# Will this change to a Trainium2 kernel pass its check?

The kernel runs 3 model parts in a row (loftr, wavlm, wan) on the 8 cores of one Trainium2 chip. It is written with Tile and Bass and kept as a source tree under src/, which a build step joins into one file. The check builds it, runs it in the instruction-level simulator with the race detector on, and compares the outputs with a reference. The source before the change passes.

## The change

~~~diff
--- a/src/common/exchange.py
+++ b/src/common/exchange.py
@@ -1,7 +1,7 @@
 ALL = [list(range(8))]
 GATHER, SCATTER, ROWS = "R p f -> S p R f", "R p S f -> S p R f", "R (S p) f -> S (R p) f"
-def _sends(tc, pairs, **how):
-    with tc.collective(replica_groups=ALL, shared_outs=[dst for dst, _ in pairs], sems=len(pairs)) as cc:
+def _sends(tc, pairs, stream=None, **how):
+    with tc.collective(replica_groups=ALL, shared_outs=[dst for dst, _ in pairs], sems=len(pairs), stream=stream) as cc:
         incs = [cc.remote_dma_broadcast_einops(dst, src, remote_sem=got, **how) for got, (dst, src) in zip(cc.sems, pairs)]
         for got, inc, (dst, _) in zip(cc.sems, incs, pairs):
             cc.wait_inc(got, inc, acquire=[dst])
@@ -13,5 +13,5 @@
     pool = tc.nc.gpsimd
     gate = pool.keepalive_nop([pool.lower_ap(after)])
     with tc.issue_after(gate.ins):
-        gather(tc, (dst, src), pattern=pattern)
+        _sends(tc, [(dst, src)], stream="quiet", repeat=pattern)
 
--- a/src/schedule.py
+++ b/src/schedule.py
@@ -30,77 +30,76 @@
     y0_all = nc.dram_tensor("y0_all", [8, 80, 768], BF16)
     y1_all = nc.dram_tensor("y1_all", [8, 64, 768], BF16)
     loftr.opening(h, s, k, l, ins)
-    with s.block(h, "stream_loftr"):
-        loftr_front.later_loads(s, l, ins, ("o", "mup"))
+    with s.block(h, "stream_loftr", small=s.late):
+        wan_loads.mem_rows(s, n, ins)
+        wan_loads.cross_columns(s, n, ins)
+        wan_loads.bias_rows(s.late, nc.sync, n, ins)
+        loftr_front.later_loads(s, l, ins, ("o",))
     wavlm.zeros(h, k, w)
     exchange.scatter(tc, (l["l_got"][:, :], l["l_send"][:, :]), pattern=exchange.ROWS)
     loftr.inside(h, k, l)
+    wan.mem_columns(h, k, n)
     with h.section("small_wavlm", [s.late]):
         wavlm_loads.small_loads(h, s.late, nc.scalar, k, w, ins)
     loftr.prefix(h, k, l)
     exchange.scatter(tc, (l["l_pab"][:, :], l["l_pre"][:, :]), pattern=exchange.ROWS)
+    wan.cross_project(h, k, n)
     with h.section("small_wan", [s.late]):
         wan_loads.vector_rows(h, s.late, nc.scalar, k["rows2"], ins)
     with s.block(h, "stream_wavlm", gate=l["l_pab"]):
-        loftr_front.later_loads(s, l, ins, ("mdown",))
+        loftr_front.later_loads(s, l, ins, ("mup", "mdown"))
         wavlm_loads.loads(s, w, ins)
         wan_loads.slot_columns(h, s, n, ins)
+    exchange.quiet_gather(
+        tc, n["n_kv2g"][:, :, :, :, :].rearrange("p t a r c -> p (t a) r c"), flat(n["n_kvs2"], "p t a c -> p (t a) c"),
+        "R p j c -> S p j R c", l["l_pab"][:, :])
     loftr.closing(h, k, l)
     wavlm.vector_table(h, k, w)
     wan.cond(h, k, n)
     wavlm.project(h, s, k, w, l["l_y"], l["l_y"][:, :, 0:NA])
     exchange.gather(tc, (flat(w["w_kg"]), flat3(w["w_ks"])), (w["w_vg"][:, :, :], w["w_vs"][:, :]))
     loftr.rows_out(h, k, l)
-    wan.keep_warm(h, k, 14)
+    wan.cross_keys(h, k, n)
+    wan.keep_warm(h, k, 8)
     wavlm.attention(h, s, k, w, l["l_y"], l["l_y"][:, :, 0:NA])
     with s.block(h, "stream_mod", gate=w["w_vg"], small=s.late):
-        wan_loads.mem_rows(s, n, ins)
-        wavlm_loads.ffn_loads(s, w, ins)
         wan_loads.mod_columns(s, n, ins, 0)
         wan_loads.mod_columns(s, n, ins, 1)
+        wavlm_loads.ffn_loads(s, w, ins)
         wan_loads.late_small(h, s.late, nc.sync, n, ins)
     exchange.gather(tc, *((flat(w[f"w_xg{c}"]), flat3(w[f"w_nb{c}"])) for c in range(2)))
-    wan.mem_columns(h, k, n)
     wan.modulation(h, k, n)
     exchange.gather(tc, (n["n_modg"][:, :].rearrange("p (r c) -> p r c", r=8), n["n_msend"][:, :]))
     exchange.quiet_gather(tc, y0_all[:, :, :], l["l_ynat"][:, :], "R p f -> S R p f", w["w_xg1"][:, :, :, :])
     with s.block(h, "stream_cross", gate=w["w_xg1"]):
-        wan_loads.cross_columns(s, n, ins)
-        wan_loads.square(s, n, ins, "cq", range(0, 1))
+        wan_loads.square(s, n, ins, "cq", range(0, 3))
     wavlm.feed_forward(h, k, w)
     exchange.scatter(tc, *((flat(w[f"w_parts{c}"]), flat(w[f"w_part{c}"])) for c in range(2)))
     wan.spread(h, k, n)
     wan.fold(h, n, range(0, 6))
-    wan.cross_project(h, k, n)
+    wan.keep_warm(h, k, 8)
     with s.block(h, "stream_o", gate=w["w_parts1"]):
-        wan_loads.square(s, n, ins, "cq", range(1, 3))
-        wan_loads.square(s, n, ins, "o", range(0, 1))
+        wan_loads.square(s, n, ins, "o", range(0, 3))
     wavlm.finish(h, k, w)
-    exchange.quiet_gather(
-        tc, n["n_kv2g"][:, :, :, :, :].rearrange("p t a r c -> p (t a) r c"), flat(n["n_kvs2"], "p t a c -> p (t a) c"),
-        "R p j c -> S p j R c", w["w_parts1"][:, :, :, :])
     wan.input_norm(h, k, n, w)
     exchange.gather(tc, (flat(n["n_ng"]), flat3(n["n_wn"])))
     wan.rope_tables(h, k, n)
     with s.block(h, "stream_cq", gate=n["n_ng"]):
         wan_loads.square(s, n, ins, "cq", range(3, 4))
-        wan_loads.square(s, n, ins, "o", range(1, 3))
+        wan_loads.square(s, n, ins, "o", range(3, 4))
+        wan_loads.square(s, n, ins, "co", range(0, 1))
     wan.keep_warm(h, k, 8)
     wan.queries_keys(h, k, n)
     exchange.gather(tc, (n["n_sg"][:, :], n["n_srow"][:, :]), pattern="R p f -> S (R p) f")
     wan.values_rope(h, k, n)
     wan.keep_warm(h, k, 6, bank=5)
     with s.block(h, "stream_co", gate=n["n_sg"]):
-        wan_loads.square(s, n, ins, "o", range(3, 4))
-        wan_loads.square(s, n, ins, "co", range(0, 2))
+        wan_loads.square(s, n, ins, "co", range(1, 4))
     wan.self_attention(h, k, n)
     exchange.scatter(tc, (flat(n["n_recv"]), flat(n["n_send"])))
-    wan.cross_keys(h, k, n)
-    wan.keep_warm(h, k, 8)
+    wan.keep_warm(h, k, 10)
     wan.zeros(h, n)
     wavlm.rows_out(h, k, w)
-    with s.block(h, "stream_last", gate=n["n_recv"]):
-        wan_loads.square(s, n, ins, "co", range(2, 4))
     wan.token_stages(h, k, n, w)
     with s.block(h, "stream_ffn"):
         wan_loads.feed_forward(s, n, ins)
--- a/src/wan/loads.py
+++ b/src/wan/loads.py
@@ -42,15 +42,17 @@
 def feed_forward(s, t, ins):
     s.load(t["n_wup"][:, :, :], weight_view(ins["wan_w_up"]), t["n_wup"])
     s.load(t["n_wdown"][:, :, :], ins["wan_w_down"].rearrange("(k p) n -> p k n", p=112), t["n_wdown"])
+def bias_rows(lane, engine, t, ins):
+    for i, name in enumerate(("b_ck", "b_cv")):
+        lane.up(engine.dma_start(out=t["n_bckv"][0:1, i * 192 : i * 192 + 192], in_=ins["wan_" + name].unsqueeze(0)), 16)
+    lane.holds(t["n_bckv"])
 def late_small(h, lane, engine, t, ins):
     for i, name in enumerate(("b_o", "b_cq", "b_co", "b_down")):
         lane.up(engine.dma_start(out=t["n_bias"][:, i, :], in_=ins["wan_" + name].rearrange("(n p) -> n p", p=128)), 16)
-    for i, name in enumerate(("b_ck", "b_cv")):
-        lane.up(engine.dma_start(out=t["n_bckv"][0:1, i * 192 : i * 192 + 192], in_=ins["wan_" + name].unsqueeze(0)), 16)
     half = h.me(engine) % 2
     for i, name in enumerate(("cos", "sin")):
         src = ins["wan_" + name].rearrange("(a p) d -> p a d", p=128)
         lane.up(engine.dma_start(out=t["n_csn"][:, i * 6 : i * 6 + 4, :], in_=src), 16)
         lane.up(engine.dma_start(out=t["n_csn"][:, i * 6 + 4 : i * 6 + 6, :], in_=src[:, bass.ds(half * 2, 2), :]), 16)
-    lane.holds(t["n_bias"], t["n_bckv"], t["n_csn"])
+    lane.holds(t["n_bias"], t["n_csn"])
 
--- a/src/wan/plan.py
+++ b/src/wan/plan.py
@@ -9,16 +9,16 @@
     *((f"n_hg{c}", [128, 8, 3, 64], BF16, "W1", 36864 + 3072 * c) for c in range(4)),
     *((f"n_part{c}", [128, 8, 3, 64], BF16, "W1", 49152 + 3072 * c) for c in range(4)),
     *((f"n_parts{c}", [128, 8, 3, 64], BF16, "W1", 61440 + 3072 * c) for c in range(4)),
-    ("n_raw", [128, 12, 3, 256], BF16, "WM", 0),
+    ("n_raw", [128, 12, 3, 256], BF16, "W1", 0),
     ("n_wckv", [128, 12, 384], BF16, "WM", 18432),
     ("n_wf", [128, 6, 6, 128], BF16, "WF", 0),
-    ("n_mem", [128, 2, 1536], BF16, "W1", 18432),
-    ("n_memT", [128, 12, 256], BF16, "W1", 24576),
-    ("n_junk", [128, 1536], BF16, "W2", 27648),
+    ("n_mem", [128, 2, 1536], BF16, "W2", 36864),
+    ("n_memT", [128, 12, 256], BF16, "W2", 27648),
+    ("n_junk", [128, 1536], BF16, "AC", 0),
     ("n_junk32", [128, 2, 3, 128], F32, "W2", 30720),
-    ("n_kvs2", [128, 2, 2, 192], BF16, "AC", 23744),
-    ("n_kv2g", [128, 2, 2, 8, 192], BF16, "AC", 0),
-    ("n_k2T", [128, 12, 256], BF16, "AC", 12288),
+    ("n_kvs2", [128, 2, 2, 192], BF16, "AC", 31232),
+    ("n_kv2g", [128, 2, 2, 8, 192], BF16, "WM", 0),
+    ("n_k2T", [128, 12, 256], BF16, "WM", 12288),
     ("n_modg", [128, 72], F32, "CK", 15456),
     ("n_mods", [128, 72], F32, "CK", 15744),
     ("n_sc", [128, 12], BF16, "CK", 16032),
@@ -29,20 +29,20 @@
     ("n_gg", [128, 12], F32, "CK", 16224),
     ("n_r2", [128, 2], F32, "CK", 16288),
     ("n_bias", [12, 4, 128], BF16, "CK", 7264),
-    ("n_bckv", [1, 384], BF16, "CK", 8544),
+    ("n_bckv", [1, 384], BF16, "CK", 5152),
     ("n_wn", [128, 6, 64], BF16, "AC", 29888),
     ("n_ng", [128, 8, 6, 64], BF16, "W2", 18432),
     ("n_csn", [128, 12, 64], BF16, "W1", 64512),
     ("n_dup", [128, 12, 128], BF16, "W2", 24576),
     ("n_cs", [128, 2, 768], BF16, "WM", 24576),
-    ("n_kq", [128, 1792], BF16, "WM", 0),
-    ("n_rot", [128, 1792], BF16, "WM", 3584),
-    ("n_sqr", [128, 2, 512], BF16, "WM", 7168),
-    ("n_t1", [128, 2, 512], BF16, "WM", 9216),
+    ("n_kq", [128, 1792], BF16, "AC", 0),
+    ("n_rot", [128, 1792], BF16, "AC", 3584),
+    ("n_sqr", [128, 2, 512], BF16, "AC", 7168),
+    ("n_t1", [128, 2, 512], BF16, "AC", 9216),
     ("n_t2", [128, 2, 512], BF16, "AC", 33472),
-    ("n_rk", [128, 512], F32, "WM", 11264),
-    ("n_p", [128, 3, 512], BF16, "WM", 13312),
-    ("n_v", [128, 4, 256], BF16, "WM", 16384),
+    ("n_rk", [128, 512], F32, "AC", 11264),
+    ("n_p", [128, 3, 512], BF16, "AC", 13312),
+    ("n_v", [128, 4, 256], BF16, "AC", 16384),
     ("n_pT", [128, 4, 768], BF16, "WM", 18432),
     ("n_srow", [1, 1024], BF16, "AC", 25280),
     ("n_sg", [8, 1024], BF16, "AC", 31424),
@@ -56,18 +56,18 @@
     ("n_x2b", [128, 12, 64], BF16, "W2", 39936),
     ("n_x3", [128, 12, 64], F32, "W2", 41472),
     ("n_x3b", [128, 12, 64], BF16, "W2", 44544),
-    ("n_q2p", [128, 6, 4, 64], BF16, "WM", 0),
-    ("n_p2", [128, 6, 256], BF16, "WM", 3072),
-    ("n_pT2", [128, 12, 128], BF16, "WM", 6144),
-    ("n_cmix", [128, 12, 64], BF16, "WM", 9216),
-    ("n_c", [128, 12, 64], F32, "WM", 10752),
-    ("n_sq", [128, 12, 64], BF16, "WM", 13824),
-    ("n_n", [128, 12, 64], BF16, "WM", 15360),
-    *((f"n_h3{c}", [128, 3, 64], BF16, "WM", 16896 + 384 * c) for c in range(4)),
+    ("n_q2p", [128, 6, 4, 64], BF16, "AC", 0),
+    ("n_p2", [128, 6, 256], BF16, "AC", 3072),
+    ("n_pT2", [128, 12, 128], BF16, "AC", 6144),
+    ("n_cmix", [128, 12, 64], BF16, "AC", 9216),
+    ("n_c", [128, 12, 64], F32, "AC", 10752),
+    ("n_sq", [128, 12, 64], BF16, "AC", 13824),
+    ("n_n", [128, 12, 64], BF16, "AC", 15360),
+    *((f"n_h3{c}", [128, 3, 64], BF16, "AC", 16896 + 384 * c) for c in range(4)),
     ("n_rs", [128, 64], F32, "AC", 22528),
     ("n_hid", [112, 5, 512], BF16, "WM", 18432),
-    ("n_y", [128, 12, 64], BF16, "WM", 0),
-    ("n_ynat", [128, 768], BF16, "WM", 3072),
-    ("n_yall", [128, 8, 768], BF16, "AC", 0),
+    ("n_y", [128, 12, 64], BF16, "AC", 0),
+    ("n_ynat", [128, 768], BF16, "AC", 3072),
+    ("n_yall", [128, 8, 768], BF16, "WM", 0),
 ]
 
~~~

## Review

The change moves tiles between WM, W1, W2 and AC, moves loads earlier and adds a stream argument "quiet" to a collective. The order of loads and stages in the schedule decides which tiles are alive together. What does the schedule say before the change, line by line, up to line 80?

~~~text
$ cat -n src/schedule.py | sed -n '1,80p'
1	from src.common import consts, exchange
2	from src.common.arena import Arena, BF16
3	from src.common.lanes import Hands, Lane
4	from src.common.stream import Stream
5	from src.loftr import front as loftr_front
6	from src.loftr import layer as loftr
7	from src.loftr import plan as loftr_plan
8	from src.loftr.config import NA, NB
9	from src.wan import layer as wan
10	from src.wan import loads as wan_loads
11	from src.wan import plan as wan_plan
12	from src.wavlm import layer as wavlm
13	from src.wavlm import plan as wavlm_plan
14	from src.wavlm import qkv as wavlm_loads
15	def flat(t, pattern="p a b c -> p a (b c)"):
16	    return t[:, :, :, :].rearrange(pattern)
17	def flat3(t):
18	    return t[:, :, :].rearrange("p a b -> p (a b)")
19	def run(tc, ins, outs):
20	    nc = tc.nc
21	    arena = Arena(nc)
22	    h = Hands(tc)
23	    s = Stream(tc)
24	    s.small, s.rows, s.late, s.v = (Lane(tc, None, n) for n in ("small", "rows", "late", "v"))
25	    k = arena.plan(consts.ROWS)
26	    l, w, n = arena.plan(loftr_plan.ROWS), arena.plan(wavlm_plan.ROWS), arena.plan(wan_plan.ROWS)
27	    ins = {name: v[:] for name, v in ins.items()}
28	    ins["table"] = nc.inline_tensor(consts.table_data(), name="table_in")[:, :]
29	    ins["percore"] = nc.inline_tensor(consts.per_core_data().reshape(8 * 128, consts.PER_CORE), name="percore_in")[:, :]
30	    y0_all = nc.dram_tensor("y0_all", [8, 80, 768], BF16)
31	    y1_all = nc.dram_tensor("y1_all", [8, 64, 768], BF16)
32	    loftr.opening(h, s, k, l, ins)
33	    with s.block(h, "stream_loftr"):
34	        loftr_front.later_loads(s, l, ins, ("o", "mup"))
35	    wavlm.zeros(h, k, w)
36	    exchange.scatter(tc, (l["l_got"][:, :], l["l_send"][:, :]), pattern=exchange.ROWS)
37	    loftr.inside(h, k, l)
38	    with h.section("small_wavlm", [s.late]):
39	        wavlm_loads.small_loads(h, s.late, nc.scalar, k, w, ins)
40	    loftr.prefix(h, k, l)
41	    exchange.scatter(tc, (l["l_pab"][:, :], l["l_pre"][:, :]), pattern=exchange.ROWS)
42	    with h.section("small_wan", [s.late]):
43	        wan_loads.vector_rows(h, s.late, nc.scalar, k["rows2"], ins)
44	    with s.block(h, "stream_wavlm", gate=l["l_pab"]):
45	        loftr_front.later_loads(s, l, ins, ("mdown",))
46	        wavlm_loads.loads(s, w, ins)
47	        wan_loads.slot_columns(h, s, n, ins)
48	    loftr.closing(h, k, l)
49	    wavlm.vector_table(h, k, w)
50	    wan.cond(h, k, n)
51	    wavlm.project(h, s, k, w, l["l_y"], l["l_y"][:, :, 0:NA])
52	    exchange.gather(tc, (flat(w["w_kg"]), flat3(w["w_ks"])), (w["w_vg"][:, :, :], w["w_vs"][:, :]))
53	    loftr.rows_out(h, k, l)
54	    wan.keep_warm(h, k, 14)
55	    wavlm.attention(h, s, k, w, l["l_y"], l["l_y"][:, :, 0:NA])
56	    with s.block(h, "stream_mod", gate=w["w_vg"], small=s.late):
57	        wan_loads.mem_rows(s, n, ins)
58	        wavlm_loads.ffn_loads(s, w, ins)
59	        wan_loads.mod_columns(s, n, ins, 0)
60	        wan_loads.mod_columns(s, n, ins, 1)
61	        wan_loads.late_small(h, s.late, nc.sync, n, ins)
62	    exchange.gather(tc, *((flat(w[f"w_xg{c}"]), flat3(w[f"w_nb{c}"])) for c in range(2)))
63	    wan.mem_columns(h, k, n)
64	    wan.modulation(h, k, n)
65	    exchange.gather(tc, (n["n_modg"][:, :].rearrange("p (r c) -> p r c", r=8), n["n_msend"][:, :]))
66	    exchange.quiet_gather(tc, y0_all[:, :, :], l["l_ynat"][:, :], "R p f -> S R p f", w["w_xg1"][:, :, :, :])
67	    with s.block(h, "stream_cross", gate=w["w_xg1"]):
68	        wan_loads.cross_columns(s, n, ins)
69	        wan_loads.square(s, n, ins, "cq", range(0, 1))
70	    wavlm.feed_forward(h, k, w)
71	    exchange.scatter(tc, *((flat(w[f"w_parts{c}"]), flat(w[f"w_part{c}"])) for c in range(2)))
72	    wan.spread(h, k, n)
73	    wan.fold(h, n, range(0, 6))
74	    wan.cross_project(h, k, n)
75	    with s.block(h, "stream_o", gate=w["w_parts1"]):
76	        wan_loads.square(s, n, ins, "cq", range(1, 3))
77	        wan_loads.square(s, n, ins, "o", range(0, 1))
78	    wavlm.finish(h, k, w)
79	    exchange.quiet_gather(
80	        tc, n["n_kv2g"][:, :, :, :, :].rearrange("p t a r c -> p (t a) r c"), flat(n["n_kvs2"], "p t a c -> p (t a) c"),
~~~

The diff shows the moved rows of the wan plan. Which rows of the loftr plan place a tile in W1, W2, WM, WF, AC or CK, and at which offset?

~~~text
$ grep -rnE 'BF16, "|F32, "|F32R, "|I32, "' src/loftr
src/loftr/plan.py:3:    ("l_wk", [128, 6, 768], BF16, "W1", 0),
src/loftr/plan.py:4:    ("l_wv", [128, 6, 768], BF16, "W1", 9216),
src/loftr/plan.py:5:    ("l_wq", [128, 6, 768], BF16, "W1", 18432),
src/loftr/plan.py:6:    ("l_wo", [128, 6, 768], BF16, "W1", 27648),
src/loftr/plan.py:7:    ("l_wup", [128, 6, 1536], BF16, "W1", 36864),
src/loftr/plan.py:8:    ("l_wdown", [128, 12, 768], BF16, "W1", 55296),
src/loftr/plan.py:9:    ("l_bias", [12, 5, 128], BF16, "CK", 7264),
src/loftr/plan.py:10:    ("l_bv", [1, 768], BF16, "CK", 8544),
src/loftr/plan.py:11:    ("l_vrows", [128, 128], BF16, "CK", 10080),
src/loftr/plan.py:12:    ("l_xrow", [80, 768], BF16, "AC", 1856),
src/loftr/plan.py:13:    ("l_xT", [128, 6, 80], BF16, "AC", 3392),
src/loftr/plan.py:14:    ("l_c", [128, 6, 80], F32, "AC", 4352),
src/loftr/plan.py:15:    ("l_sq", [128, 6, 80], BF16, "AC", 6272),
src/loftr/plan.py:16:    ("l_rs", [128, 80], F32, "AC", 7232),
src/loftr/plan.py:17:    ("l_n", [128, 6, 80], BF16, "AC", 7552),
src/loftr/plan.py:18:    ("l_h", [128, 6, 80], BF16, "AC", 8512),
src/loftr/plan.py:19:    ("l_kT", [128, 6, 80], BF16, "AC", 9472),
src/loftr/plan.py:20:    ("l_e1", [128, 480], F32, "AC", 10432),
src/loftr/plan.py:21:    ("l_e2", [128, 480], F32, "AC", 12352),
src/loftr/plan.py:22:    ("l_qbd", [128, 6, 2, 80], BF16, "AC", 14272),
src/loftr/plan.py:23:    ("l_v1", [80, 12, 65], BF16, "AC", 16192),
src/loftr/plan.py:24:    ("l_knat", [80, 768], BF16, "AC", 17760),
src/loftr/plan.py:25:    ("l_send", [128, 780], BF16, "AC", 19296),
src/loftr/plan.py:26:    ("l_got", [128, 780], BF16, "AC", 26496),
src/loftr/plan.py:27:    ("l_pre", [128, 780], BF16, "AC", 28064),
src/loftr/plan.py:28:    ("l_pab", [128, 780], BF16, "AC", 29632),
src/loftr/plan.py:29:    ("l_sm", [80, 12, 80], BF16, "AC", 33344),
src/loftr/plan.py:30:    ("l_x1", [128, 6, 80], F32, "AC", 36864),
src/loftr/plan.py:31:    ("l_mix", [80, 768], BF16, "AC", 10432),
src/loftr/plan.py:32:    ("l_mixT", [128, 6, 80], BF16, "AC", 12352),
src/loftr/plan.py:33:    ("l_x1b", [128, 6, 80], BF16, "AC", 17760),
src/loftr/plan.py:34:    ("l_hid", [128, 12, 80], BF16, "AC", 20864),
src/loftr/plan.py:35:    ("l_y", [128, 6, 80], BF16, "AC", 22784),
src/loftr/plan.py:36:    ("l_ynat", [80, 768], BF16, "AC", 23744),
~~~

Which rows of the wavlm plan place a tile in the regions that the change uses, and at which offset?

~~~text
$ grep -rnE 'BF16, "|F32, "|F32R, "|I32, "' src/wavlm
src/wavlm/plan.py:3:    ("w_wk", [128, 6, 768], BF16, "W2", 0),
src/wavlm/plan.py:4:    ("w_wv", [128, 6, 768], BF16, "W2", 9216),
src/wavlm/plan.py:5:    ("w_wq", [128, 6, 768], BF16, "W2", 18432),
src/wavlm/plan.py:6:    ("w_wo", [128, 6, 768], BF16, "W2", 27648),
src/wavlm/plan.py:7:    ("w_wup", [128, 6, 384], BF16, "W2", 36864),
src/wavlm/plan.py:8:    ("w_wdown", [128, 3, 768], BF16, "W2", 41472),
src/wavlm/plan.py:9:    ("w_bias", [6, 5, 128], BF16, "CK", 10336),
src/wavlm/plan.py:10:    ("w_bv", [1, 768], BF16, "CK", 11616),
src/wavlm/plan.py:11:    ("w_mixT", [128, 6, 64], BF16, "CK", 13152),
src/wavlm/plan.py:12:    ("w_vs", [64, 768], BF16, "CK", 13920),
src/wavlm/plan.py:13:    ("w_pos", [128, 6, 256], BF16, "WF", 0),
src/wavlm/plan.py:14:    ("w_qbd", [128, 6, 2, 64], BF16, "WF", 3072),
src/wavlm/plan.py:15:    ("w_vn", [128, 2, 768], BF16, "WF", 4608),
src/wavlm/plan.py:16:    ("w_vg", [64, 8, 768], BF16, "AC", 0),
src/wavlm/plan.py:17:    ("w_kg", [128, 8, 6, 64], BF16, "AC", 12288),
src/wavlm/plan.py:18:    ("w_ks", [128, 6, 64], BF16, "AC", 18432),
src/wavlm/plan.py:19:    ("w_neg", [128, 6], F32, "AC", 19200),
src/wavlm/plan.py:20:    ("w_sum", [128, 6], F32, "AC", 19232),
src/wavlm/plan.py:21:    ("w_x1", [128, 6, 64], F32, "AC", 19456),
src/wavlm/plan.py:22:    ("w_x1b", [128, 6, 64], BF16, "AC", 20992),
src/wavlm/plan.py:23:    ("w_rs", [128, 64], F32, "AC", 21760),
src/wavlm/plan.py:24:    ("w_sq", [128, 6, 64], BF16, "AC", 22016),
src/wavlm/plan.py:25:    ("w_p", [128, 6, 256], BF16, "AC", 25280),
src/wavlm/plan.py:26:    ("w_pT", [128, 12, 128], BF16, "AC", 28352),
src/wavlm/plan.py:27:    ("w_c", [128, 6, 64], F32, "AC", 31424),
src/wavlm/plan.py:28:    ("w_n", [128, 6, 64], F32, "AC", 32960),
src/wavlm/plan.py:29:    *((f"w_nb{c}", [128, 3, 64], BF16, "AC", 34496 + 384 * c) for c in range(2)),
src/wavlm/plan.py:30:    ("w_hid", [128, 3, 512], BF16, "AC", 35264),
src/wavlm/plan.py:31:    *((f"w_xg{c}", [128, 8, 3, 64], BF16, "W2", 3072 * c) for c in range(2)),
src/wavlm/plan.py:32:    *((f"w_part{c}", [128, 8, 3, 64], BF16, "W2", 6144 + 3072 * c) for c in range(2)),
src/wavlm/plan.py:33:    *((f"w_parts{c}", [128, 8, 3, 64], BF16, "W2", 12288 + 3072 * c) for c in range(2)),
src/wavlm/plan.py:34:    ("w_x2", [128, 6, 64], F32, "AC", 25280),
src/wavlm/plan.py:35:    ("w_x2b", [128, 6, 64], BF16, "AC", 26816),
src/wavlm/plan.py:36:    ("w_y", [128, 6, 64], BF16, "AC", 27584),
src/wavlm/plan.py:37:    ("w_ynat", [64, 768], BF16, "AC", 28352),
~~~

How does Arena lay regions, and does it release a tile when the next one that shares its bytes is made?

~~~text
$ cat -n src/common/arena.py | sed -n '1,70p'
1	from concourse import mybir
2	BF16, F32 = mybir.dt.bfloat16, mybir.dt.float32
3	SIZES = dict(W1=73728, W2=46080, WM=27648, WF=9216, CK=16384, AC=38912)
4	def region_starts():
5	    at, out = 0, {}
6	    for name, size in SIZES.items():
7	        out[name] = at
8	        at += size
9	    return out, at
10	STARTS, TOTAL = region_starts()
11	class Arena:
12	    def __init__(self, nc):
13	        self.nc = nc
14	        self.base = -(-nc.sbuf_base // 32) * 32
15	        self.fence = nc.alloc_sbuf_tensor("arena", [128, TOTAL], mybir.dt.uint8, align_bytes=32)
16	        self.placed = {}
17	    def place(self, name, shape, dtype, region, offset=0):
18	        size = mybir.dt.size(dtype)
19	        for n in shape[1:]:
20	            size *= n
21	        assert offset % 32 == 0 and offset + size <= SIZES[region], (name, offset, size, region)
22	        t = self.nc.alloc_sbuf_tensor_at(name, list(shape), dtype, offset=self.base + STARTS[region] + offset)
23	        self.placed[name] = t
24	        return t
25	    def plan(self, rows):
26	        return {name: self.place(name, shape, dtype, region, offset) for name, shape, dtype, region, offset in rows}
~~~

Arena places tensors at fixed offsets and releases none of them. Which tiles do the stages in lines 1 to 80 of src/wan/layer.py use, in particular mem_columns, cross_project and cross_keys?

~~~text
$ cat -n src/wan/layer.py | sed -n '1,80p'
1	from src.common import ffn
2	from src.common.lanes import GELU, LN_EXP
3	from src.common.warm import warm
4	from src.wan import close, crosskv, mod, qkv, rope, selfatt, tokens
5	from src.wan.config import B_UP, KA, KB, KT, QA, QB, UP_ROWS, UP_TILES
6	def _names(t, *ns):
7	    return [t["n_" + n] for n in ns]
8	def cond(h, k, t):
9	    with h.section("wan_cond"):
10	        mod.silu(h, k, t)
11	        h.table(LN_EXP)
12	        h.act.holds(t["n_mods"], k["vecs2"])
13	        h.dve.holds(*_names(t, "sc", "mods"), k["vecs2"])
14	def modulation(h, k, t):
15	    with h.section("wan_mod"):
16	        mod.columns(h, k, t, h.bank[7])
17	        h.pe.holds(*_names(t, "wmod", "sc"), h.bank[7])
18	        h.dve.holds(t["n_msend"], k["vecs2"], h.bank[7])
19	def keep_warm(h, k, count, bank=7):
20	    with h.section("warm"):
21	        warm(h, k, h.bank[bank], count)
22	        h.pe.holds(k["ident"], h.bank[bank])
23	def mem_columns(h, k, t):
24	    with h.section("wan_mem"):
25	        crosskv.turn_mem(h, k, t, h.bank[0:3])
26	        h.pe.holds(*_names(t, "mem", "memT"), k["ident"], *h.bank[0:3])
27	        h.act.holds(t["n_memT"], h.bank[1])
28	        h.dve.holds(t["n_memT"], h.bank[0], h.bank[2])
29	def cross_project(h, k, t):
30	    with h.section("wan_cross_project"):
31	        crosskv.project(h, k, t, h.bank[3:5])
32	        h.pe.holds(*_names(t, "memT", "wckv", "bckv"), k["ones"], *h.bank[3:5])
33	        h.act.holds(t["n_kvs2"], h.bank[4])
34	        h.dve.holds(t["n_kvs2"], h.bank[3])
35	def cross_keys(h, k, t):
36	    with h.section("wan_keys"):
37	        crosskv.keys(h, k, t, h.bank[0:3])
38	        h.pe.holds(t["n_kv2g"], k["ident"], *h.bank[0:3])
39	        h.act.holds(*_names(t, "kv2g", "junk", "r2", "gg", "k2T"), *h.bank[0:3])
40	        h.dve.holds(*_names(t, "kv2g", "gg", "r2", "k2T"), k["vecs2"], *h.bank[0:3])
41	def spread(h, k, t):
42	    with h.section("wan_spread"):
43	        mod.slot_bias(h, k, t, h.bank[5], mod.spread(h, t))
44	        h.pe.holds(*_names(t, "raw", "mod0"), h.bank[5])
45	        h.dve.holds(*_names(t, "mod0", "modg", "mods", "bslot", "btmp"), k["vecs2"], k["percore"], h.bank[5])
46	def fold(h, t, rows):
47	    with h.section("wan_fold"):
48	        mod.fold(h, t, rows)
49	        h.act.holds(*_names(t, "raw", "mods", "junk32"))
50	        h.dve.holds(*_names(t, "raw", "mods", "wf", "junk32"))
51	def rope_tables(h, k, t):
52	    with h.section("wan_tables"):
53	        rope.tables(h, k, t, h.bank[4:6])
54	        h.pe.holds(t["n_dup"], k["ident"], *h.bank[4:6])
55	        h.act.holds(t["n_cs"], h.bank[5])
56	        h.dve.holds(*_names(t, "csn", "dup", "cs"), h.bank[4])
57	def input_norm(h, k, t, w):
58	    with h.section("wan_input"):
59	        close.input_norm(h, k, t, w, lambda i: None)
60	        h.pe.holds(w["w_y"], w["w_sq"], k["ones"], *h.bank[6:8])
61	        h.act.holds(w["w_c"], w["w_sq"], w["w_rs"], h.bank[7])
62	        h.dve.holds(w["w_y"], w["w_c"], w["w_rs"], t["n_wn"], *h.bank[6:8])
63	def queries_keys(h, k, t):
64	    with h.section("wan_qk"):
65	        qkv.project(h, k, t)
66	        h.pe.holds(*_names(t, "ng", "wf", "sqr"), k["cols"], *h.bank[0:6])
67	        h.act.holds(*_names(t, "sqr", "bslot"), *h.bank[0:6])
68	        h.dve.holds(*_names(t, "kq", "bslot"), k["vecs2"], *h.bank[0:6])
69	def values_rope(h, k, t):
70	    with h.section("wan_rope"):
71	        done = []
72	        for i, slot in enumerate((KA, KB, QA, QB)):
73	            done.append(rope.rotate(
74	                h, k, t, at=qkv.AT[slot], n=qkv.WIDTH[slot], bank=h.bank[i], buffer=i % 2, free=done[i - 2] if i > 1 else 0,
75	                table=512 if slot == QB else 0))
76	        qkv.values(h, t)
77	        h.pe.holds(*_names(t, "ng", "wf", "kq"), k["swap"], *h.bank[0:4], *h.bank[6:8])
78	        h.act.holds(t["n_v"], *h.bank[6:8])
79	        h.pool.holds(*_names(t, "kq", "cs", "t1"))
80	        h.dve.holds(*_names(t, "v", "cs", "t1", "t2", "rot"), *h.bank[0:4], *h.bank[6:8])
~~~

Hazards: (1) n_junk at AC 0 against w_vg, (2) moved n_mem, n_memT, n_kvs2, n_bckv against other tiles. The wavlm plan puts w_vg at AC 0 with 64 by 8 by 768 values, and n_junk moves to AC 0. Which lines in src/ name w_vg, w_kg or n_junk, or take them from a table?

~~~text
$ grep -rnE 'w_vg|w_kg|n_junk"|"junk|"vg"|"kg"' src
src/wan/layer.py:39:        h.act.holds(*_names(t, "kv2g", "junk", "r2", "gg", "k2T"), *h.bank[0:3])
src/wan/layer.py:49:        h.act.holds(*_names(t, "raw", "mods", "junk32"))
src/wan/layer.py:50:        h.dve.holds(*_names(t, "raw", "mods", "wf", "junk32"))
src/wan/crosskv.py:39:        act.then(nc.scalar.activation(t["n_junk"][:, :], src, ACT.Square, accum_out=t["n_r2"][:, tt : tt + 1]))
src/wan/plan.py:17:    ("n_junk", [128, 1536], BF16, "W2", 27648),
src/wavlm/layer.py:30:        h.pe.holds(*_names(t, "kg", "qbd", "pos", "p", "vn", "pT", "mixT", "wo", "bias", "x1b", "sq"), *used)
src/wavlm/plan.py:16:    ("w_vg", [64, 8, 768], BF16, "AC", 0),
src/wavlm/plan.py:17:    ("w_kg", [128, 8, 6, 64], BF16, "AC", 12288),
src/wavlm/attend.py:9:    vg = t["w_vg"][:, :, :].rearrange("p (w a b) f -> p w a b f", w=2, a=2)
src/wavlm/attend.py:12:    s.v.holds(t["w_vn"], t["w_vg"])
src/wavlm/attend.py:16:            out, lhsT=t["w_qbd"][:, pair, :, :], rhs=t["w_kg"][:, bass.ds(first, 4), pair, :], start=False, stop=True,
src/schedule.py:52:    exchange.gather(tc, (flat(w["w_kg"]), flat3(w["w_ks"])), (w["w_vg"][:, :, :], w["w_vs"][:, :]))
src/schedule.py:56:    with s.block(h, "stream_mod", gate=w["w_vg"], small=s.late):
~~~

Hazard 1 turns on how Tile and the simulator treat tensors placed over one another, as Arena does with alloc_sbuf_tensor_at. Which documentation lines speak of overlapping tensors or of a read of bytes that another tensor overwrote?

~~~text
$ grep -rnE 'alloc_sbuf_tensor_at|overlap.*tensor|another tensor|overwrit|stale' docs
(library or docs, not printed)
~~~

Arena places each row at the offset that its plan gives, and n_bckv moves to CK 5152. Which tiles does consts.ROWS place in CK, from which byte to which?

~~~text
$ cat -n src/common/consts.py | sed -n '1,45p'
1	import numpy as np
2	from concourse import mybir
3	from src.common.arena import BF16, F32
4	ALU = mybir.AluOpType
5	TOKENS = 80
6	IDENT, FLIP, SWAP, EARLIER, EVERY, CAUSAL, TABLE = 0, 128, 256, 384, 512, 640, 720
7	HALF, PER_CORE = 0, 8
8	ROWS = [
9	    ("ident", [128, 128], BF16, "CK", 0),
10	    ("flip", [128, 128], BF16, "CK", 256),
11	    ("swap", [128, 128], BF16, "CK", 512),
12	    ("ones", [128, 128], BF16, "CK", 768),
13	    ("causal", [80, 80], BF16, "CK", 1024),
14	    ("pick80", [12, 12, 80], BF16, "CK", 1184),
15	    ("pick64", [12, 12, 64], BF16, "CK", 3104),
16	    ("earlier", [128, 128], BF16, "CK", 4640),
17	    ("every", [128, 128], BF16, "CK", 4896),
18	    ("percore", [128, PER_CORE], F32, "CK", 6688),
19	    ("cols", [128, 4], BF16, "CK", 16128),
20	    ("vecs", [128, 24], F32, "CK", 6752),
21	    ("vecs2", [128, 104], F32, "CK", 6848),
22	    ("rows2", [128, 128], BF16, "WF", 7680),
23	    ("eye", [128, 128], F32, "AC", 0),
24	    ("table", [128, TABLE - 128], F32, "AC", 20864),
25	]
26	def table_data():
27	    t = np.zeros((128, TABLE), np.float32)
28	    eye = np.eye(128, dtype=np.float32)
29	    t[:, IDENT : IDENT + 128] = eye
30	    half = np.fliplr(np.eye(64, dtype=np.float32))
31	    t[0:64, FLIP : FLIP + 64] = half
32	    t[64:128, FLIP + 64 : FLIP + 128] = half
33	    for i in range(64):
34	        t[2 * i + 1, SWAP + 2 * i] = -1.0
35	        t[2 * i, SWAP + 2 * i + 1] = 1.0
36	    same = np.tile(np.eye(16, dtype=np.float32), (8, 8))
37	    before = np.kron(np.triu(np.ones((8, 8), np.float32), 1), np.ones((16, 16), np.float32))
38	    t[:, EARLIER : EARLIER + 128] = same * before
39	    t[:, EVERY : EVERY + 128] = same
40	    for r in range(80):
41	        for c in range(80):
42	            t[r, CAUSAL + c] = float(r <= c and (c < 64 or r >= 64))
43	    return t
44	def per_core_data():
45	    t = np.zeros((8, 128, PER_CORE), np.float32)
~~~

attend.py lines 9 and 12 take w_vg in the attention section that follows cross_keys in the changed order; CK 5152 to 5920 lies between every (4896 plus 256) and percore (6688). How does attend.py read w_vg, on which engine and lane?

~~~text
$ cat -n src/wavlm/attend.py | sed -n '1,60p'
1	from concourse import bass, mybir
2	from src.common import attend
3	from src.wavlm.config import N
4	BF16 = mybir.dt.bfloat16
5	def window_attention(h, s, k, t):
6	    nc, pe, act, dve = h.nc, h.pe, h.act, h.dve
7	    first = (h.me(nc.tensor) // 4) * 4
8	    window = h.me(nc.sync) // 4
9	    vg = t["w_vg"][:, :, :].rearrange("p (w a b) f -> p w a b f", w=2, a=2)
10	    for b in range(2):
11	        s.v.up(nc.sync.dma_start(out=t["w_vn"][b * 64 : b * 64 + 64, :, :], in_=vg[:, window, :, b, :]), 16)
12	    s.v.holds(t["w_vn"], t["w_vg"])
13	    def score(pair, out):
14	        nc.tensor.matmul(out, lhsT=k["flip"][:, :], rhs=t["w_pos"][:, pair, :], start=True, stop=False, skip_group_check=True)
15	        return nc.tensor.matmul(
16	            out, lhsT=t["w_qbd"][:, pair, :, :], rhs=t["w_kg"][:, bass.ds(first, 4), pair, :], start=False, stop=True,
17	            skip_group_check=True,
18	        )
19	    done = attend.weights(
20	        h, k, score=score, banks=h.bank[0:3], p=t["w_p"], pT=t["w_pT"], neg=t["w_neg"], total=t["w_sum"], turn_banks=h.bank[3:5],
21	    )
22	    pe.wait(s.v, s.v.n)
23	    for part in range(2):
24	        bank = h.bank[part]
25	        pe.wait(*done[part])
26	        for i in range(3):
27	            pair = part * 3 + i
28	            for rt in range(2):
29	                ins = nc.tensor.matmul(
30	                    bank[:, i * 128 : (i + 1) * 128], lhsT=t["w_vn"][:, rt, pair * 128 : (pair + 1) * 128],
31	                    rhs=t["w_pT"][:, pair * 2 + rt, :], start=rt == 0, stop=rt == 1,
32	                )
33	        mixed = pe.up(ins)
34	        for half, (lane, copy) in enumerate(((act, nc.scalar.copy), (dve, nc.vector.tensor_copy))):
35	            rows = slice(half * 64, half * 64 + 64)
36	            lane.wait(pe, mixed)
37	            src = bank[rows, 0:384].rearrange("p (k n) -> p k n", n=128)[:, :, half * 64 : half * 64 + 64]
38	            lane.up(copy(t["w_mixT"][rows, part * 3 : part * 3 + 3, :], src))
~~~

The docs grep pointed to 02-tile.md lines 154 and 160 on alias placement and done. What order does Tile give to accesses of aliased tensors across critical sections?

~~~text
$ cat -n docs/trainium-docs/programming-models/02-tile.md | sed -n '148,180p'
(library or docs, not printed)
~~~

The docs grep did not show a rule on reading bytes that another tensor overwrote. Do lines of the library state a check in the simulator or in Tile for reads of bytes last written through another tensor?

~~~text
$ grep -rnE 'now another tensor|last written (by|through)|other tensor'"'"'s|another tensor'"'"'s|written through|foreign|owner of|uninitiali[sz]ed read|stale read' lib/concourse
(library or docs, not printed)
~~~

attend.py 7 to 12 shows SP's DMA copying w_vg's rows of window me // 4 into w_vn. The grep pointed to bass_interp_rust.pyi 461. When does the simulator raise on a read of another tensor's bytes?

~~~text
$ cat -n lib/concourse/bass_interp_rust.pyi | sed -n '452,470p'
(library or docs, not printed)
~~~

bass_interp_rust.pyi 461 to 463 says that a read of bytes last written through another tensor raises by default. On hazard 1, n_junk's 3072 bytes lie on w_vg ranks 0 and 1. The quiet stream's barrier stays open. Does the check report a read of w_vg bytes that n_junk wrote?

## Verdict

1. The change moves n_junk from W2 27648 to AC 0 and calls cross_keys after the gather of w_vg, before wavlm.attention. Before, cross_keys ran after self_attention, behind that reader.
2. w_vg is AC 0, [64, 8, 768] BF16 (wavlm/plan.py 16), 1536 bytes a rank. n_junk is 1536 BF16, 3072 bytes: ranks 0 and 1. crosskv.py 39 writes it on nc.scalar.
3. attend.py 8 to 11 then copies w_vg into w_vn by an nc.sync DMA for window me // 4; cores 0 to 3 read ranks 0 to 3.
4. For critical sections with done=, Tile counts tensors that alloc_sbuf_tensor_at puts on common bytes under different names as aliases, save a tensor for which the kernel builds its own SBTensorHandle. Except among the instructions within one body, it orders accesses to aliases as it orders overlapping accesses to one tensor (02-tile.md 154), so this is likely no data race: gather, overwrite, read. By default the simulator raises on a read that finds bytes last written through another tensor (bass_interp_rust.pyi 461 to 463). That should fire, ahead of any output comparison.
5. n_bckv at CK 5152 to 5920 is clear of every, which ends at 5152, and percore at 6688. n_kvs2 at AC 31232 starts behind l_pab's end, 29632 + 1560.
6. Open: n_memT against w_wo and n_mem against w_wup, likely ordered as aliases; the late lane; the quiet stream's barrier and Pool order, which could deadlock first, judged unlikely.

Forecast: bad read.

## The check

~~~text
tile_stack_loftr_wavlm_wan.py: 37 modules, 1868 lines
E   concourse.bass_interp.WorkerFailure: Worker process crashed during simulation: 1 (exit code 1), 2 (exit code 1), 3 (exit code 1), 4 (exit code 1)
E   Worker 1 raised RuntimeError: Attempt to read data for sbuf tensor timed_kernel/w_vg_157 (id: 70) accessed memory that's potentially conflicting with
E     - timed_kernel/n_junk_215 (debug: Some(OpDebugInfo(OpDebugInfoData { op_name: None, tensorizer_id: None, filename: Some("tile_stack_loftr_wavlm_wan.py"), lineno: Some(25), bass_funcname: Some("common_arena__Arena.place"), kernel_name: Some("test_tile_stack_loftr_wavlm_wan:timed_kernel"), 
E    [len(self.mem_ids) = 185]
E   caused by RuntimeError: in instruction I-1248: OpDebugInfo(OpDebugInfoData { op_name: None, tensorizer_id: None, filename: Some("tile_stack_loftr_wavlm_wan.py"), lineno: Some(1513), bass_funcname: Some("wavlm_attend__window_attention"), kernel_name: Some("test_tile_stack_loftr_wavlm_wan:timed_kernel"), 
E   (The other workers' errors are in this exception's `raised`, and on stderr.)
1 failed
~~~

## Finding the cause

The check gave a bad read: worker 1 read w_vg over bytes of n_junk in wavlm_attend. Whether workers 2 to 4 failed on the same pair is not shown by those lines. Which tensors do the error lines of check.log name for each worker?

~~~text
$ grep -rnE 'Attempt to read|potentially conflicting|- timed_kernel/|Worker [0-9]+ raised' check.log
33:RuntimeError: Attempt to read data for sbuf tensor timed_kernel/w_vg_157 (id: 70) accessed memory that's potentially conflicting with
53:RuntimeError: Attempt to read data for sbuf tensor timed_kernel/w_vg_157 (id: 70) accessed memory that's potentially conflicting with
73:RuntimeError: Attempt to read data for sbuf tensor timed_kernel/w_vg_157 (id: 70) accessed memory that's potentially conflicting with
93:RuntimeError: Attempt to read data for sbuf tensor timed_kernel/w_vg_157 (id: 70) accessed memory that's potentially conflicting with
110:E   Worker 1 raised RuntimeError: Attempt to read data for sbuf tensor timed_kernel/w_vg_157 (id: 70) accessed memory that's potentially conflicting with
111:E     - timed_kernel/n_junk_215 (debug: Some(OpDebugInfo(OpDebugInfoData { op_name: None, tensorizer_id: None, filename: Some("tile_stack_loftr_wavlm_wan.py"), lineno: Some(25), bass_funcname: Some("common_arena__Arena.place"), kernel_name: Some("test_tile_stack_loftr_wavlm_wan:ti
~~~

The message names w_vg and n_junk in the changed source, and n_junk needs 3072 bytes that are free while cross_keys runs before attention. Which rows of all plans lie in WM after the change, and at which offsets?

~~~text
$ grep -rnE '"WM"' src
src/wan/plan.py:13:    ("n_wckv", [128, 12, 384], BF16, "WM", 18432),
src/wan/plan.py:20:    ("n_kv2g", [128, 2, 2, 8, 192], BF16, "WM", 0),
src/wan/plan.py:21:    ("n_k2T", [128, 12, 256], BF16, "WM", 12288),
src/wan/plan.py:37:    ("n_cs", [128, 2, 768], BF16, "WM", 24576),
src/wan/plan.py:46:    ("n_pT", [128, 4, 768], BF16, "WM", 18432),
src/wan/plan.py:68:    ("n_hid", [112, 5, 512], BF16, "WM", 18432),
src/wan/plan.py:71:    ("n_yall", [128, 8, 768], BF16, "WM", 0),
~~~

The printed failure is at the attention's copy of w_vg. For a place at WM 18432, the last use of n_wckv and the first of n_pT and n_hid decide. Which lines of src/wan name wckv, pT or hid?

~~~text
$ grep -rnE 'wckv|n_pT"|"pT"|n_hid|"hid"|"junk|n_junk"' src/wan
src/wan/layer.py:32:        h.pe.holds(*_names(t, "memT", "wckv", "bckv"), k["ones"], *h.bank[3:5])
src/wan/layer.py:39:        h.act.holds(*_names(t, "kv2g", "junk", "r2", "gg", "k2T"), *h.bank[0:3])
src/wan/layer.py:49:        h.act.holds(*_names(t, "raw", "mods", "junk32"))
src/wan/layer.py:50:        h.dve.holds(*_names(t, "raw", "mods", "wf", "junk32"))
src/wan/layer.py:85:        h.pe.holds(*_names(t, "sg", "rot", "p", "v", "pT"), k["ones"], k["ident"], *h.bank)
src/wan/layer.py:86:        h.act.holds(*_names(t, "rk", "rq", "p", "neg", "tot", "pT", "send", "bslot"), *h.bank)
src/wan/layer.py:87:        h.dve.holds(*_names(t, "rk", "rq", "rot", "p", "neg", "tot", "pT", "send", "bslot"), k["percore"], *h.bank)
src/wan/layer.py:108:        have = ffn.up(h, x=x, w=t["n_wup"], bias=bias, hid=t["n_hid"], tiles=UP_TILES, rows=UP_ROWS, banks=h.bank)
src/wan/layer.py:110:        ffn.down(h, hid=t["n_hid"], w=t["n_wdown"], part=part, tiles=UP_TILES, rows=UP_ROWS, banks=h.bank, have=have, reuse=UP_TILES)
src/wan/layer.py:111:        h.pe.holds(*x, *_names(t, "wup", "wdown", "hid"), *h.bank)
src/wan/layer.py:112:        h.act.holds(t["n_hid"], k["vecs2"], *h.bank)
src/wan/crosskv.py:27:            ins = nc.tensor.matmul(out, lhsT=t["n_memT"][:, kk, tt * 128 : tt * 128 + 128], rhs=t["n_wckv"][:, kk, :], start=False, stop=kk == 11)
src/wan/crosskv.py:39:        act.then(nc.scalar.activation(t["n_junk"][:, :], src, ACT.Square, accum_out=t["n_r2"][:, tt : tt + 1]))
src/wan/plan.py:13:    ("n_wckv", [128, 12, 384], BF16, "WM", 18432),
src/wan/plan.py:17:    ("n_junk", [128, 1536], BF16, "AC", 0),
src/wan/plan.py:46:    ("n_pT", [128, 4, 768], BF16, "WM", 18432),
src/wan/plan.py:68:    ("n_hid", [112, 5, 512], BF16, "WM", 18432),
src/wan/loads.py:28:        s.load(t["n_wckv"][:, :, i * 192 : i * 192 + 192], weight_view(ins["wan_" + name]), t["n_wckv"])
src/wan/selfatt.py:56:        moved[u] = (lane, lane.up(copy(t["n_pT"][:, :, u * 128 : u * 128 + 128], view.rearrange("p (r t) -> p r t", r=4))))
src/wan/selfatt.py:70:        ins = nc.tensor.matmul(h.bank[0][:, :], lhsT=t["n_v"][:, rt, 0:128], rhs=t["n_pT"][:, rt, 0:512], start=rt == 0, stop=rt == 3)
src/wan/selfatt.py:81:        ins = nc.tensor.matmul(h.bank[1][:, 0:256], lhsT=t["n_v"][:, rt, 128:256], rhs=t["n_pT"][:, rt, 512:768], start=rt == 0, stop=rt == 3)
~~~

The failure shows cross_keys standing between the gather of w_vg and its reader. In which order does the changed schedule run cross_project, the kv gather, cross_keys, attention and later stages?

~~~text
$ cat -n src/schedule.py | sed -n '32,105p'
32	    loftr.opening(h, s, k, l, ins)
33	    with s.block(h, "stream_loftr", small=s.late):
34	        wan_loads.mem_rows(s, n, ins)
35	        wan_loads.cross_columns(s, n, ins)
36	        wan_loads.bias_rows(s.late, nc.sync, n, ins)
37	        loftr_front.later_loads(s, l, ins, ("o",))
38	    wavlm.zeros(h, k, w)
39	    exchange.scatter(tc, (l["l_got"][:, :], l["l_send"][:, :]), pattern=exchange.ROWS)
40	    loftr.inside(h, k, l)
41	    wan.mem_columns(h, k, n)
42	    with h.section("small_wavlm", [s.late]):
43	        wavlm_loads.small_loads(h, s.late, nc.scalar, k, w, ins)
44	    loftr.prefix(h, k, l)
45	    exchange.scatter(tc, (l["l_pab"][:, :], l["l_pre"][:, :]), pattern=exchange.ROWS)
46	    wan.cross_project(h, k, n)
47	    with h.section("small_wan", [s.late]):
48	        wan_loads.vector_rows(h, s.late, nc.scalar, k["rows2"], ins)
49	    with s.block(h, "stream_wavlm", gate=l["l_pab"]):
50	        loftr_front.later_loads(s, l, ins, ("mup", "mdown"))
51	        wavlm_loads.loads(s, w, ins)
52	        wan_loads.slot_columns(h, s, n, ins)
53	    exchange.quiet_gather(
54	        tc, n["n_kv2g"][:, :, :, :, :].rearrange("p t a r c -> p (t a) r c"), flat(n["n_kvs2"], "p t a c -> p (t a) c"),
55	        "R p j c -> S p j R c", l["l_pab"][:, :])
56	    loftr.closing(h, k, l)
57	    wavlm.vector_table(h, k, w)
58	    wan.cond(h, k, n)
59	    wavlm.project(h, s, k, w, l["l_y"], l["l_y"][:, :, 0:NA])
60	    exchange.gather(tc, (flat(w["w_kg"]), flat3(w["w_ks"])), (w["w_vg"][:, :, :], w["w_vs"][:, :]))
61	    loftr.rows_out(h, k, l)
62	    wan.cross_keys(h, k, n)
63	    wan.keep_warm(h, k, 8)
64	    wavlm.attention(h, s, k, w, l["l_y"], l["l_y"][:, :, 0:NA])
65	    with s.block(h, "stream_mod", gate=w["w_vg"], small=s.late):
66	        wan_loads.mod_columns(s, n, ins, 0)
67	        wan_loads.mod_columns(s, n, ins, 1)
68	        wavlm_loads.ffn_loads(s, w, ins)
69	        wan_loads.late_small(h, s.late, nc.sync, n, ins)
70	    exchange.gather(tc, *((flat(w[f"w_xg{c}"]), flat3(w[f"w_nb{c}"])) for c in range(2)))
71	    wan.modulation(h, k, n)
72	    exchange.gather(tc, (n["n_modg"][:, :].rearrange("p (r c) -> p r c", r=8), n["n_msend"][:, :]))
73	    exchange.quiet_gather(tc, y0_all[:, :, :], l["l_ynat"][:, :], "R p f -> S R p f", w["w_xg1"][:, :, :, :])
74	    with s.block(h, "stream_cross", gate=w["w_xg1"]):
75	        wan_loads.square(s, n, ins, "cq", range(0, 3))
76	    wavlm.feed_forward(h, k, w)
77	    exchange.scatter(tc, *((flat(w[f"w_parts{c}"]), flat(w[f"w_part{c}"])) for c in range(2)))
78	    wan.spread(h, k, n)
79	    wan.fold(h, n, range(0, 6))
80	    wan.keep_warm(h, k, 8)
81	    with s.block(h, "stream_o", gate=w["w_parts1"]):
82	        wan_loads.square(s, n, ins, "o", range(0, 3))
83	    wavlm.finish(h, k, w)
84	    wan.input_norm(h, k, n, w)
85	    exchange.gather(tc, (flat(n["n_ng"]), flat3(n["n_wn"])))
86	    wan.rope_tables(h, k, n)
87	    with s.block(h, "stream_cq", gate=n["n_ng"]):
88	        wan_loads.square(s, n, ins, "cq", range(3, 4))
89	        wan_loads.square(s, n, ins, "o", range(3, 4))
90	        wan_loads.square(s, n, ins, "co", range(0, 1))
91	    wan.keep_warm(h, k, 8)
92	    wan.queries_keys(h, k, n)
93	    exchange.gather(tc, (n["n_sg"][:, :], n["n_srow"][:, :]), pattern="R p f -> S (R p) f")
94	    wan.values_rope(h, k, n)
95	    wan.keep_warm(h, k, 6, bank=5)
96	    with s.block(h, "stream_co", gate=n["n_sg"]):
97	        wan_loads.square(s, n, ins, "co", range(1, 4))
98	    wan.self_attention(h, k, n)
99	    exchange.scatter(tc, (flat(n["n_recv"]), flat(n["n_send"])))
100	    wan.keep_warm(h, k, 10)
101	    wan.zeros(h, n)
102	    wavlm.rows_out(h, k, w)
103	    wan.token_stages(h, k, n, w)
104	    with s.block(h, "stream_ffn"):
105	        wan_loads.feed_forward(s, n, ins)
~~~

What do the last lines of keys write into n_k2T, and does anything there read n_junk?

~~~text
$ cat -n src/wan/crosskv.py | sed -n '32,75p'
32	def keys(h, k, t, banks):
33	    nc, pe, act, dve = h.nc, h.pe, h.act, h.dve
34	    vecs = k["vecs2"]
35	    dve.up(nc.vector.tensor_tensor(t["n_gg"][:, :], vecs[:, G_CQ : G_CQ + 12], vecs[:, G_CK : G_CK + 12], ALU.mult))
36	    gains = dve.n
37	    for tt in range(2):
38	        src = t["n_kv2g"][:, tt, 0, :, :].rearrange("p r c -> p (r c)")
39	        act.then(nc.scalar.activation(t["n_junk"][:, :], src, ACT.Square, accum_out=t["n_r2"][:, tt : tt + 1]))
40	    scale = norms.rsqrt(h, t["n_r2"][:, :], t["n_r2"][:, :], 1.0 / D, EPS)
41	    dve.wait(act, scale)
42	    for tt in range(2):
43	        src = t["n_kv2g"][:, tt, 0, :, :].rearrange("p r c -> p (r c)")
44	        ins = nc.vector.tensor_scalar(src, src, t["n_r2"][:, tt : tt + 1], None, ALU.mult)
45	    pe.wait(dve, dve.up(ins))
46	    act.wait(dve, gains)
47	    free = {}
48	    for b in range(3):
49	        bank = banks[b]
50	        view = bank[:, :].bitcast(BF16)
51	        for i in range(4):
52	            head = b * 4 + i
53	            for tt in range(2):
54	                src = t["n_kv2g"][:, tt, 0, :, :].rearrange("p r c -> p (r c)")[:, head * 128 : head * 128 + 128]
55	                ins = nc.tensor.transpose(view[:, i * 256 + tt * 128 : i * 256 + tt * 128 + 128], src, k["ident"][:, :])
56	        turned = pe.up(ins)
57	        lane = act if b % 2 else dve
58	        lane.wait(pe, turned)
59	        for i in range(4):
60	            head = b * 4 + i
61	            out, src, g = t["n_k2T"][:, head, :], view[:, i * 256 : i * 256 + 256], t["n_gg"][:, head : head + 1]
62	            if lane is act:
63	                ins = nc.scalar.activation(out, src, ACT.Copy, scale=g)
64	            else:
65	                ins = nc.vector.tensor_scalar(out, src, g, None, ALU.mult)
66	        lane.up(ins)
~~~

crosskv.py 32 to 66 shows n_junk written at 39 and not read in keys; schedule.py runs cross_project at 46 and cross_keys at 62. In WM, n_k2T ends at 18432, and n_wckv, n_pT and n_hid share the bytes from there on. Does the check pass with n_junk at WM 18432?

Workers 1 to 4 (cores 0 to 3) crashed. The message of worker 1 names a read of w_vg over bytes of n_junk, in window_attention; lines 33, 53, 73 and 93 of check.log each name a failed read of w_vg. The changed plan.py 17 puts n_junk, 3072 bytes, at AC 0, on ranks 0 and 1 of w_vg, which the gather at schedule.py 60 fills. The change also moves cross_keys to line 62, so crosskv.py 39 squares into n_junk before attention at line 64. There attend.py 11 copies w_vg's window, ranks 0 to 3 on those cores, into w_vn. At WM 18432 n_junk starts where n_k2T ends, 12288 + 6144. Its bytes belong earlier to n_wckv, read in cross_project at line 46, and later to n_pT, written in selfatt.py 56, and n_hid of the later feed_forward.

~~~diff
--- a/src/wan/plan.py
+++ b/src/wan/plan.py
@@ -14,7 +14,7 @@
     ("n_wf", [128, 6, 6, 128], BF16, "WF", 0),
     ("n_mem", [128, 2, 1536], BF16, "W2", 36864),
     ("n_memT", [128, 12, 256], BF16, "W2", 27648),
-    ("n_junk", [128, 1536], BF16, "AC", 0),
+    ("n_junk", [128, 1536], BF16, "WM", 18432),
     ("n_junk32", [128, 2, 3, 128], F32, "W2", 30720),
     ("n_kvs2", [128, 2, 2, 192], BF16, "AC", 31232),
     ("n_kv2g", [128, 2, 2, 8, 192], BF16, "WM", 0),
~~~

The check likely passes: n_junk no longer touches w_vg, and its new bytes are dead between cross_project and self_attention. The quiet stream and the moved n_mem, n_memT and n_kvs2 have not been seen past this point, so a later failure there remains possible.

~~~text
tile_stack_loftr_wavlm_wan.py: 37 modules, 1868 lines
Relative error of output 0 in the simulator: 3.018e-03
Relative error of output 1 in the simulator: 8.437e-03
Relative error of output 2 in the simulator: 8.072e-03
1 passed
~~~

## Why

The change fails because src/wan/plan.py moves n_junk, 3072 bytes, to AC 0, onto ranks 0 and 1 of w_vg, while src/schedule.py moves cross_keys between the gather that fills w_vg and wavlm.attention. Line 39 of src/wan/crosskv.py writes n_junk; line 11 of src/wavlm/attend.py then copies w_vg into w_vn, and the message of worker 1 names w_vg and n_junk in window_attention. Moving n_junk alone to WM 18432 made the check pass, with cross_keys left in its new place, which bears out the shared bytes as the cause; no run moved cross_keys back alone. In these runs, the check failed where n_junk was written between the filling and the reading of a tile on the same bytes, and held where that write came after the earlier tile's last reader and before the later tile was filled.

Read before the verdict: src/schedule.py:1-80, src/common/arena.py:1-70, src/wan/layer.py:1-80, src/common/consts.py:1-45, src/wavlm/attend.py:1-60, docs/trainium-docs/programming-models/02-tile.md:148-180, lib/concourse/bass_interp_rust.pyi:452-470.
